# Will this change to a Trainium2 kernel pass its check?

The kernel runs 3 model parts in a row (bertl, mixerl, mpt1b) on the 8 cores of one Trainium2 chip. It is written with Tile and Bass and kept as a source tree under src/, which a build step joins into one file. The check builds it, runs it in the instruction-level simulator with the race detector on, and compares the outputs with a reference. The source before the change passes.

## The change

~~~diff
--- a/src/bertl/attention.py
+++ b/src/bertl/attention.py
@@ -5,6 +5,9 @@
     yield from inproj.queries_keys(k, b)
     yield from inproj.values(k, b)
 def _uses(k, s, names, pairs):
+    names = names + [n for n in sorted(k.used, key=str) if isinstance(n, str)]
+    pairs = sorted({*pairs, *(n for n in k.used if not isinstance(n, str))})
+    k.used.clear()
     for line in (s.pe, s.act, s.dve):
         if line.n:
             s.ends(line.last(), *(k.a[n] for n in names), *(k.a.pairs[i] for i in pairs))
@@ -17,19 +20,22 @@
 def head(k, b):
     names = [f"x{j}" for j in range(5 * b, 5 * b + 5)] + [f"xT{b}", "ident", "wq", "wk", "wv", "cols0", "q", "kk", "v", "bv"]
     with Section(k, f"head{b}") as s:
-        other = iter(())
-        if b:
+        if b == 0:
+            for j in range(5):
+                inproj.flip_tile(k, j)
+            columns_early(k)
+            run(_qkv(k, 0))
+        else:
             other = scores.both(k, 0, ((0, 4), (4, 1)))
+            for j in range(5, 10):
+                inproj.flip_tile(k, j, dve=False)
+                run(other, 1)
+            weave(inproj.queries_keys(k, 1), other, 2)
+            weave(inproj.values(k, 1), other, 1)
+            run(other)
             names += ["part", "row"]
-        for j in range(5 * b, 5 * b + 5):
-            inproj.flip_tile(k, j)
-            if j == 1:
-                columns_early(k)
-            run(other, 2)
-        weave(_qkv(k, b), other)
-        run(other)
         _uses(k, s, names + (["nm"] if b else ["vecs0"]), range(4))
-NAMES = ["q", "kk", "v", "row", "p0", "p1", "p2", "ones"]
+NAMES = ["q", "kk", "v", "row", "ones"]
 NORM = ["ls", "rec"]
 def block0(k):
     with Section(k, "block0") as s:
@@ -37,15 +43,15 @@
         weave(probs.mixed(k, 0, 0, 3, k.a["mixA"], 0), other)
         weave(probs.mixed(k, 0, 3, 2, k.a["mixA"], 3), other)
         run(other)
-        _uses(k, s, NAMES + NORM + ["nm", "part", "ident", "mixA"], range(4))
+        _uses(k, s, NAMES + NORM + ["nm", "part", "ident", "mixA"], [2, 3])
 def tile5(k):
     with Section(k, "tile5") as s:
         run(probs.mixed(k, 1, 0, 1, k.a["mixA"], 5))
-        _uses(k, s, NAMES + NORM + ["mixA"], range(3))
-def group_b(k, steps, last):
+        _uses(k, s, NAMES + NORM + ["mixA"], [2])
+def group_b(k, steps):
     if k.mix_b is None:
         k.mix_b = probs.mixed(k, 1, 1, 4, k.a["mixB"], 0)
     with Section(k, "group_b") as s:
-        run(k.mix_b, None if last else steps)
-        _uses(k, s, NAMES + (NORM + ["mixB"] if last else []), range(3))
+        run(k.mix_b, steps)
+        _uses(k, s, NAMES + ([] if steps else NORM + ["mixB"]), [2])
 
--- a/src/bertl/inproj.py
+++ b/src/bertl/inproj.py
@@ -1,6 +1,6 @@
 from src.bertl.config import COL
 from src.common.ctx import ACT, ALU
-def flip_tile(k, j):
+def flip_tile(k, j, dve=True):
     nc, a, s = k.nc, k.a, k.s
     x, out = a[f"x{j}"], a[f"xT{j // 5}"]
     c = slice(j % 5 * 128, (j % 5 + 1) * 128)
@@ -14,7 +14,7 @@
             mm = nc.tensor.matmul(bank[:, n * 128 : (n + 1) * 128], lhsT=x[:, f::8], rhs=a["ident"][:], start=True, stop=True)
         full = s.pe.mark(mm)
         src, dst = bank.rearrange("p (n t) -> p n t", n=4), out[:, 4 * half : 4 * half + 4, c]
-        if half:
+        if half and dve:
             s.dve.wait(full)
             k.free[i] = s.dve.mark(nc.vector.tensor_copy(out=dst, in_=src))
         else:
--- a/src/bertl/plan.py
+++ b/src/bertl/plan.py
@@ -2,16 +2,25 @@
 PLAN = {
     "part": (4384, (128, 10, 2, 2), F32, 0, 1),
     "bv": (4544, (128, 128), BF, 0, 0),
-    "wo": (34816, (128, 8, 1024), BF, 0, 2),
-    "wu": (51200, (128, 8, 512), BF, 0, 2),
-    "wd": (59392, (128, 4, 1024), BF, 0, 2),
-    "recvA": (86016, (128, 8, 96), BF, 0, 2),
-    "recvB": (87552, (128, 8, 64), BF, 0, 2),
-    "allxA0": (88576, (128, 8, 8, 48), BF, 0, 1),
-    "allxA1": (94720, (128, 8, 8, 48), BF, 0, 1),
-    "allxB": (100864, (128, 8, 8, 64), BF, 0, 2),
+    "wo": (34816, (128, 8, 1024), BF, 0, 1),
+    "hi": (34816, (96, 1024), BF, 2, 3),
+    "lo": (36864, (96, 1024), BF, 2, 3),
+    "hidB": (38912, (128, 4, 4, 128), BF, 3, 4),
+    "wu": (51200, (128, 8, 512), BF, 0, 3),
+    "wd": (59392, (128, 4, 1024), BF, 0, 4),
+    "recvA": (86016, (128, 8, 96), BF, 0, 1),
+    "recvB": (87552, (128, 8, 64), BF, 0, 1),
+    "y0B": (86016, (64, 1024), BF, 4, 4),
+    "allxA0": (88576, (128, 8, 8, 48), BF, 0, 2),
+    "allxA1": (94720, (128, 8, 8, 48), BF, 0, 2),
+    "allxB": (100864, (128, 8, 8, 64), BF, 1, 3),
     "xT0": (129536, (128, 8, 640), BF, 0, 0),
     "xT1": (139776, (128, 8, 640), BF, 0, 0),
+    "s": (133632, (128, 1024), F32, 1, 2),
+    "t": (137728, (128, 1024), F32, 1, 4),
+    "s2": (141824, (128, 1024), F32, 1, 4),
+    "x1TA": (145920, (128, 2, 8, 48), BF, 1, 1),
+    "t2": (145920, (128, 1024), F32, 2, 4),
     "wq": (150016, (128, 8, 128), BF, 0, 0),
     "wk": (152064, (128, 8, 128), BF, 0, 0),
     "wv": (154112, (128, 8, 128), BF, 0, 0),
@@ -23,39 +32,31 @@
     "p0": (168960, (128, 2, 512), BF, 0, 1),
     "p1": (171008, (128, 2, 512), BF, 0, 1),
     "p2": (173056, (128, 2, 512), BF, 0, 1),
+    "p3": (150016, (128, 2, 512), BF, 1, 1),
     "ls": (175104, (128, 512), F32, 0, 1),
     "rec": (177152, (128, 512), F32, 0, 1),
     "mixA": (179200, (128, 8, 96), BF, 0, 1),
     "mixB": (180736, (128, 8, 64), BF, 0, 1),
-    "s": (133632, (128, 1024), F32, 1, 3),
-    "t": (137728, (128, 1024), F32, 1, 3),
-    "s2": (141824, (128, 1024), F32, 1, 3),
-    "t2": (145920, (128, 1024), F32, 1, 3),
-    "hi": (150016, (96, 1024), BF, 1, 2),
-    "lo": (152064, (96, 1024), BF, 1, 2),
-    "x1TA": (154112, (128, 2, 8, 48), BF, 1, 1),
-    "hidB": (156160, (128, 4, 4, 128), BF, 2, 2),
-    "y0B": (176640, (64, 1024), BF, 2, 2),
     "xbA": (183808, (96, 1024), F32, 0, 1),
     "xbB": (187904, (64, 1024), F32, 0, 1),
     "xoA": (192000, (96, 1024), BF, 0, 0),
     "xoB": (194048, (64, 1024), BF, 0, 0),
+    "nrmB": (192000, (64, 1024), BF, 1, 2),
     "nrmA": (196096, (96, 1024), BF, 1, 1),
     "r_bab": (198144, (96, 1024), F32, 0, 2),
-    "x1TB": (202240, (128, 8, 64), BF, 1, 1),
-    "hidA0": (203264, (128, 4, 3, 128), BF, 1, 1),
-    "hidA1": (206336, (128, 4, 3, 128), BF, 1, 1),
-    "y0A": (209408, (96, 1024), BF, 1, 3),
+    "x1TB": (202240, (128, 8, 64), BF, 2, 2),
+    "hidA0": (203264, (128, 4, 3, 128), BF, 2, 2),
+    "hidA1": (206336, (128, 4, 3, 128), BF, 2, 2),
+    "y0A": (209408, (96, 1024), BF, 2, 4),
 }
-PLAN["nrmB"] = (192000, (64, 1024), BF, 1, 1)
 for _i, _n in enumerate(("bo", "ga", "ba", "gm", "bm", "bd")):
-    PLAN["r_" + _n] = (67584 + 2048 * _i, (96, 1024), BF, 0, 3 if _n in ("gm", "bm") else 2)
+    PLAN["r_" + _n] = (67584 + 2048 * _i, (96, 1024), BF, 0, 4 if _n in ("gm", "bm") else 2)
 for _j in range(10):
     PLAN[f"x{_j}"] = (109056 + 2048 * _j, (128, 1024), BF, 0, 0)
 for _j in range(6):
-    PLAN[f"part{_j}"] = (109056 + 2048 * _j, (128, 1024), BF, 1, 2)
-    PLAN[f"rp{_j}"] = (121344 + 2048 * _j, (128, 1024), BF, 1, 2)
+    PLAN[f"part{_j}"] = (109056 + 2048 * _j, (128, 1024), BF, 2, 3)
+    PLAN[f"rp{_j}"] = (121344 + 2048 * _j, (128, 1024), BF, 1, 3)
 for _j in range(4):
-    PLAN[f"part{6 + _j}"] = (160256 + 2048 * _j, (128, 1024), BF, 2, 2)
-    PLAN[f"rp{6 + _j}"] = (168448 + 2048 * _j, (128, 1024), BF, 2, 2)
+    PLAN[f"part{6 + _j}"] = (43008 + 2048 * _j, (128, 1024), BF, 3, 4)
+    PLAN[f"rp{6 + _j}"] = (100864 + 2048 * _j, (128, 1024), BF, 4, 4)
 
--- a/src/bertl/probs.py
+++ b/src/bertl/probs.py
@@ -1,11 +1,12 @@
 from src.common.ctx import ACT, ALU
+LAG = 2
 def mixed(k, b, t0, n, mix, m0):
     nc, a = k.nc, k.a
     w = n * 128
     cols = slice((5 * b + t0) * 128, (5 * b + t0 + n) * 128)
     av, su = a.bank(4)[:, :w], a.bank(5)[:, :w]
     steps = []
-    for r in range(6):
+    for r in range(5 + LAG):
         s = k.s
         if r < 5:
             i = k.pair_turn = (k.pair_turn + 1) % 2
@@ -18,19 +19,21 @@
             for h in range(2):
                 one = slice(64 * h, 64 * h + 1)
                 mm = nc.tensor.matmul(pair[:, h, :w], lhsT=a["ones"][one, :], rhs=a["row"][one, cols], start=False, stop=True)
-            slot = k.p_turn = (k.p_turn + 1) % 3
+            slot = k.p_turn = (k.p_turn + 1) % 4
+            k.used |= {f"p{slot}", i}
             s.act.wait(s.pe.mark(mm), k.p_free[slot])
             e = s.act.mark(nc.scalar.activation(out=a[f"p{slot}"][:, :, :w], in_=pair[:, :, :w], func=ACT.Exp, scale=0.125))
             k.free[2 * i] = k.free[2 * i + 1] = e
             steps.append((e, slot))
-        if r > 0:
-            e, slot = steps[r - 1]
+        if r >= LAG:
+            e, slot = steps[r - LAG]
             p = a[f"p{slot}"]
+            k.used.add(f"p{slot}")
             s.pe.wait(e, k.free[4], k.free[5], k.v_ready[b])
-            for out, lhsT in ((av, a["v"][:, 5 * b + r - 1, :]), (su, a["ones"][:])):
+            for out, lhsT in ((av, a["v"][:, 5 * b + r - LAG, :]), (su, a["ones"][:])):
                 for h in range(2):
                     hp = slice(64 * h, 64 * h + 64)
-                    mm = nc.tensor.matmul(out[hp], lhsT=lhsT[:, hp], rhs=p[:, h, :w], start=r == 1, stop=r == 5)
+                    mm = nc.tensor.matmul(out[hp], lhsT=lhsT[:, hp], rhs=p[:, h, :w], start=r == LAG, stop=r == 4 + LAG)
             k.p_free[slot] = s.pe.mark(mm)
         yield
     s = k.s
--- a/src/common/ctx.py
+++ b/src/common/ctx.py
@@ -11,7 +11,8 @@
         self.a = self.sems = self.stream = self.pid = self.s = None
         self.free = [None] * 8
         self.turns = self.pair_turn = self.p_turn = self.unit = 0
-        self.p_free = [None] * 3
+        self.p_free = [None] * 4
+        self.used = set()
         self.xt_ready, self.qk_ready, self.v_ready, self.row_ready = {}, {}, {}, {}
         self.mix_b = None
 
--- a/src/common/plan.py
+++ b/src/common/plan.py
@@ -1,15 +1,15 @@
 from src.common.ctx import BF, F32
 PLAN = {
-    "ident": (0, (128, 128), BF, 0, 4),
-    "ones": (256, (128, 128), BF, 0, 4),
-    "selA": (1024, (128, 6, 96), BF, 0, 4),
-    "selB": (2176, (128, 4, 64), BF, 0, 4),
-    "s16": (2688, (128, 16), BF, 0, 4),
+    "ident": (0, (128, 128), BF, 0, 5),
+    "ones": (256, (128, 128), BF, 0, 5),
+    "selA": (1024, (128, 6, 96), BF, 0, 5),
+    "selB": (2176, (128, 4, 64), BF, 0, 5),
+    "s16": (2688, (128, 16), BF, 0, 5),
     "vecs0": (2816, (22, 128), BF, 0, 0),
-    "vecs1": (3072, (46, 128), BF, 0, 1),
-    "cols0": (3328, (128, 22), F32, 0, 2),
-    "cols1": (3424, (128, 46), F32, 0, 4),
+    "vecs1": (3072, (46, 128), BF, 0, 2),
+    "cols0": (3328, (128, 22), F32, 0, 3),
+    "cols1": (3424, (128, 46), F32, 0, 5),
 }
 for _i in range(8):
-    PLAN[f"ln{_i}"] = (3616 + 96 * _i, (128, 24), F32, 0, 4)
+    PLAN[f"ln{_i}"] = (3616 + 96 * _i, (128, 24), F32, 0, 5)
 
--- a/src/common/stream.py
+++ b/src/common/stream.py
@@ -1,4 +1,4 @@
-HEAD, BODY = 12, 3
+HEAD, BODY = 12, 4
 class Stream:
     def __init__(self, k):
         self.k, self.n, self.ring = k, 0, None
@@ -16,11 +16,21 @@
             for out, src in parts:
                 (queue or k.nc.sync).dma_start(out=out, in_=src).then_inc(sem, 16)
     def weight(self, tensor, src, c0=0):
+        k, ring = self.k, self.rings[self.ring]
         kt, m = tensor.shape[1], tensor.shape[2]
         rows = src[:, c0 : c0 + m].rearrange("(k p) m -> p k m", p=128)
-        step = max(1, 1024 // m)
-        for i in range(0, kt, step):
-            self.load(tensor, [(tensor[:, i : i + step, :], rows[:, i : i + step, :])])
+        step, at, counts = max(1, 1024 // m), self.turns[self.ring], [0] * len(ring)
+        self.n += 1
+        done = {}
+        with k.tc.tile_critical(name=f"load{self.n}", done=done):
+            for n, i in enumerate(range(0, kt, step)):
+                r = (at + n) % len(ring)
+                if counts[r]:
+                    k.nc.sync.wait_ge(ring[r], counts[r])
+                k.nc.sync.dma_start(out=tensor[:, i : i + step, :], in_=rows[:, i : i + step, :]).then_inc(ring[r], 16)
+                counts[r] += 16
+            done.update({(ring[r], c): [tensor[:]] for r, c in enumerate(counts) if c})
+        self.turns[self.ring] = at + n + 1
     def row(self, tensor, src):
         self.load(tensor, [(tensor[:], src[:].unsqueeze(0).broadcast_to(list(tensor.shape)))])
 
--- a/src/mixerl/plan.py
+++ b/src/mixerl/plan.py
@@ -1,27 +1,27 @@
 from src.common.ctx import BF, F32
 PLAN = {
-    "wtu": (6144, (128, 6, 512), BF, 0, 3),
-    "wtd": (12288, (128, 4, 768), BF, 0, 3),
-    "cwu": (18432, (128, 8, 512), BF, 0, 3),
-    "cwd": (26624, (128, 4, 1024), BF, 0, 3),
-    "r_gt": (79872, (96, 1024), BF, 0, 3),
-    "r_bt": (81920, (96, 1024), BF, 0, 3),
-    "r_bcd": (83968, (96, 1024), BF, 0, 3),
-    "h": (183808, (96, 1024), BF, 2, 2),
-    "ht": (185856, (128, 6, 128), BF, 2, 2),
-    "h1": (187392, (128, 4, 128), BF, 2, 2),
-    "o2": (188416, (128, 6, 128), BF, 2, 2),
-    "ot": (189952, (96, 1024), BF, 2, 2),
-    "x1m": (192000, (96, 1024), F32, 2, 3),
-    "n1": (196096, (96, 1024), BF, 2, 3),
-    "n1T": (203264, (128, 2, 8, 48), BF, 2, 3),
-    "alln0": (88576, (128, 8, 8, 48), BF, 2, 3),
-    "alln1": (94720, (128, 8, 8, 48), BF, 2, 3),
-    "mhid0": (109056, (128, 4, 3, 128), BF, 3, 3),
-    "mhid1": (112128, (128, 4, 3, 128), BF, 3, 3),
-    "y1": (204800, (96, 1024), BF, 3, 4),
+    "wtu": (6144, (128, 6, 512), BF, 0, 4),
+    "wtd": (12288, (128, 4, 768), BF, 0, 4),
+    "cwu": (18432, (128, 8, 512), BF, 0, 4),
+    "cwd": (26624, (128, 4, 1024), BF, 0, 4),
+    "r_gt": (79872, (96, 1024), BF, 0, 4),
+    "r_bt": (81920, (96, 1024), BF, 0, 4),
+    "r_bcd": (83968, (96, 1024), BF, 0, 4),
+    "h": (183808, (96, 1024), BF, 3, 3),
+    "ht": (185856, (128, 6, 128), BF, 2, 3),
+    "h1": (187392, (128, 4, 128), BF, 3, 3),
+    "o2": (188416, (128, 6, 128), BF, 3, 3),
+    "ot": (189952, (96, 1024), BF, 2, 3),
+    "x1m": (192000, (96, 1024), F32, 3, 4),
+    "n1": (196096, (96, 1024), BF, 3, 4),
+    "n1T": (203264, (128, 2, 8, 48), BF, 3, 4),
+    "alln0": (88576, (128, 8, 8, 48), BF, 3, 4),
+    "alln1": (94720, (128, 8, 8, 48), BF, 3, 4),
+    "mhid0": (109056, (128, 4, 3, 128), BF, 4, 4),
+    "mhid1": (112128, (128, 4, 3, 128), BF, 4, 4),
+    "y1": (204800, (96, 1024), BF, 4, 5),
 }
-for _j, _at in enumerate((67584, 69632, 71680, 77824, 131584, 86016)):
-    PLAN[f"mpart{_j}"] = (115200 + 2048 * _j, (128, 1024), BF, 3, 3)
-    PLAN[f"mrp{_j}"] = (_at, (128, 1024), BF, 3, 3)
+for _j, _at in enumerate((67584, 69632, 71680, 77824, 133632, 135680)):
+    PLAN[f"mpart{_j}"] = (115200 + 2048 * _j, (128, 1024), BF, 4, 4)
+    PLAN[f"mrp{_j}"] = (_at, (128, 1024), BF, 3, 4)
 
--- a/src/mpt1b/plan.py
+++ b/src/mpt1b/plan.py
@@ -1,17 +1,17 @@
 from src.common.ctx import BF, F32
 PLAN = {
-    "palln": (127488, (128, 8, 8, 32), BF, 3, 4),
-    "phT": (88576, (128, 16, 256), BF, 4, 4),
-    "phid": (96768, (128, 8, 2, 128), BF, 4, 4),
-    "pn": (117248, (96, 1024), BF, 4, 4),
-    "pnT": (119296, (128, 8, 32), BF, 4, 4),
+    "palln": (127488, (128, 8, 8, 32), BF, 4, 5),
+    "phT": (88576, (128, 16, 256), BF, 5, 5),
+    "phid": (96768, (128, 8, 2, 128), BF, 5, 5),
+    "pn": (117248, (96, 1024), BF, 5, 5),
+    "pnT": (119296, (128, 8, 32), BF, 5, 5),
 }
 for _i in range(4):
-    PLAN[f"pwd{_i}"] = (34816 + 8192 * _i, (128, 8, 512), BF, 3, 4)
+    PLAN[f"pwd{_i}"] = (34816 + 8192 * _i, (128, 8, 512), BF, 5, 5)
 for _i in range(2):
-    PLAN[f"pwu{_i}"] = (150016 + 16384 * _i, (128, 16, 512), BF, 3, 4)
+    PLAN[f"pwu{_i}"] = (150016 + 16384 * _i, (128, 16, 512), BF, 2, 5)
 for _i in range(8):
-    PLAN[f"prp{_i}"] = (100864 + 1024 * _i, (128, 512), BF, 3, 4)
-    PLAN[f"ppart{_i}"] = (109056 + 1024 * _i, (128, 512), BF, 4, 4)
-    PLAN[f"y2_{_i}"] = (67584 + 1024 * _i, (16, 512), BF, 4, 4)
+    PLAN[f"prp{_i}"] = (100864 + 1024 * _i, (128, 512), BF, 5, 5)
+    PLAN[f"ppart{_i}"] = (109056 + 1024 * _i, (128, 512), BF, 5, 5)
+    PLAN[f"y2_{_i}"] = (67584 + 1024 * _i, (16, 512), BF, 5, 5)
 
--- a/src/schedule.py
+++ b/src/schedule.py
@@ -19,7 +19,8 @@
     k = Ctx(tc, ins, outs)
     k.a = Arena(tc.nc, plan_of([plan.PLAN, bertl_plan.PLAN, mixerl_plan.PLAN, mpt1b_plan.PLAN]))
     k.sems, k.stream = Sems(tc), stream.Stream(k)
-    k.every = [tc.nc.dram_tensor(f"every{i}", list(o.shape), BF) for i, o in enumerate(outs)]
+    k.every = [tc.nc.dram_tensor(f"every{i}", list(o.shape), BF) for i, o in enumerate(outs[:2])]
+    k.pieces = [tc.nc.dram_tensor(f"piece{i}", [128, 512], BF) for i in range(len(PIECES))]
     with tc.manual_schedule():
         tc.nc.scalar.preload_act_table_set("natural_log_exp_and_others")
         consts.matrices(k)
@@ -42,6 +43,9 @@
 def rows_out(k, link, i, first, last, src):
     dst = k.every[i][128 * first : 128 * last, :].rearrange("(j r q) c -> j r q c", r=8, q=16)
     link.gather(dst, src, "R (j q) c -> S j R q c", q=16)
+def copy_out(k, i, tiles):
+    for j in tiles:
+        k.nc.sync.dma_start(out=k.outs[i][128 * j : 128 * j + 128, :], in_=k.every[i][128 * j : 128 * j + 128, :])
 def first_link(k):
     a = k.a
     with Link(k, "attention", 4, [a[n][:] for n in ("recvA", "recvB", "allxA0", "allxA1")]) as link:
@@ -52,9 +56,9 @@
         attention.block0(k)
         attention.tile5(k)
         link.scatter(a["recvA"][:], a["mixA"][:], "R p S t -> S p R t")
-        attention.group_b(k, 3, False)
+        attention.group_b(k, 4)
         rows.out_proj(k, "A")
-        attention.group_b(k, None, True)
+        attention.group_b(k, None)
         k.nc.scalar.preload_act_table_set("gelu_apprx_tanh_and_others")
         link.scatter(a["recvB"][:], a["mixB"][:], "R p S t -> S p R t")
         rows.flip(k, "A")
@@ -91,6 +95,7 @@
             up(k, "wu", "allxB", "hidB", m, "bertl")
         for j in (6, 7):
             mlp.down(k, a["wd"], a["hidB"], j - 6, a[f"part{j}"])
+        mpt1b_loads.up(k)
         tokens.up(k)
         tokens.down(k)
         link.scatter(a["ot"][:], a["o2"][:], "R (S q) j c -> S (j q) (R c)", S=8, q=16)
@@ -112,6 +117,8 @@
         for c in range(2):
             for m in range(4):
                 up(k, "cwu", f"alln{c}", f"mhid{c}", m, "mixerl")
+            if c == 0:
+                copy_out(k, 0, range(6))
             for j in range(3 * c, 3 * c + 3):
                 mlp.down(k, a["cwd"], a[f"mhid{c}"], j % 3, a[f"mpart{j}"])
                 send_part(k, link, f"mrp{j}", f"mpart{j}")
@@ -119,14 +126,14 @@
                     rows.add_up(k, "B", [6, 7, 8, 9])
                     rows.second_norm(k, "B")
                     rows_out(k, link, 0, 6, 10, a["y0B"][:])
-                    mpt1b_loads.up(k)
+                if j == 3:
+                    copy_out(k, 0, range(6, 10))
         channels.finish(k, 0)
         mpt1b_rows.norm(k)
         channels.finish(k, 1)
-        k.nc.sync.dma_start(out=k.outs[0][:, :], in_=k.every[0][:, :])
 def fourth_link(k):
     a = k.a
-    every = [k.every[1][:, :], *(k.every[2][128 * g : 128 * g + 128, 512 * n : 512 * n + 512] for g, n in PIECES)]
+    every = [k.every[1][:, :], *(p[:, :] for p in k.pieces)]
     with Link(k, "mpt", 18, [a[n][:] for n in ("palln", *(f"prp{i}" for i in range(8)))] + every) as link:
         mpt1b_rows.flip(k)
         link.gather(a["palln"][:], a["pnT"][:], "R p k t -> S p R k t")
@@ -134,7 +141,7 @@
         rows_out(k, link, 1, 0, 6, a["y1"][:])
         for m in range(8):
             mlp.up(k, a[f"pwu{m // 4}"], a["phT"], a["phid"], m, None, 0, wm=m % 4)
-        k.nc.sync.dma_start(out=k.outs[1][:, :], in_=k.every[1][:, :])
+        copy_out(k, 1, range(6))
         for i, (g, n) in enumerate(PIECES):
             mlp.down(k, a[f"pwd{n}"], a["phid"], g, a[f"ppart{i}"])
             link.scatter(a[f"prp{i}"][:], a[f"ppart{i}"][:], "R (S x) n -> S (R x) n", S=8)
@@ -144,8 +151,7 @@
             finish_piece(k, link, i)
 def finish_piece(k, link, i):
     g, n = PIECES[i]
-    at = k.every[2][128 * g : 128 * g + 128, 512 * n : 512 * n + 512]
     mpt1b_rows.finish(k, i)
-    link.gather(at.rearrange("(j r q) c -> j r q c", r=8, q=8), k.a[f"y2_{i}"][:], "R (j q) c -> S j R q c", q=8)
-    k.nc.sync.dma_start(out=k.outs[2][128 * g : 128 * g + 128, 512 * n : 512 * n + 512], in_=at)
+    link.gather(k.pieces[i][:, :].rearrange("(j r q) c -> j r q c", r=8, q=8), k.a[f"y2_{i}"][:], "R (j q) c -> S j R q c", q=8)
+    k.nc.sync.dma_start(out=k.outs[2][128 * g : 128 * g + 128, 512 * n : 512 * n + 512], in_=k.pieces[i][:, :])
 
~~~

## Review

The diff moves the call mpt1b_loads.up in src/schedule.py from the third link to an earlier one and shifts many plan phases by one. Which sections and links does src/schedule.py run, in what order, and where do the loads and gathers stand today?

~~~text
$ cat -n src/schedule.py | sed -n '1,80p'
1	from src.bertl import attention, rows
2	from src.bertl import config as bertl
3	from src.bertl import loads as bertl_loads
4	from src.bertl import plan as bertl_plan
5	from src.common import consts, mlp, plan, stream
6	from src.common.arena import Arena, plan_of
7	from src.common.ctx import BF, Ctx
8	from src.common.exchange import Link
9	from src.common.section import Sems
10	from src.mixerl import channels, tokens
11	from src.mixerl import config as mixerl
12	from src.mixerl import loads as mixerl_loads
13	from src.mixerl import plan as mixerl_plan
14	from src.mpt1b import loads as mpt1b_loads
15	from src.mpt1b import plan as mpt1b_plan
16	from src.mpt1b import rows as mpt1b_rows
17	from src.mpt1b.config import LAG, PIECES
18	def run(tc, ins, outs):
19	    k = Ctx(tc, ins, outs)
20	    k.a = Arena(tc.nc, plan_of([plan.PLAN, bertl_plan.PLAN, mixerl_plan.PLAN, mpt1b_plan.PLAN]))
21	    k.sems, k.stream = Sems(tc), stream.Stream(k)
22	    k.every = [tc.nc.dram_tensor(f"every{i}", list(o.shape), BF) for i, o in enumerate(outs)]
23	    with tc.manual_schedule():
24	        tc.nc.scalar.preload_act_table_set("natural_log_exp_and_others")
25	        consts.matrices(k)
26	        bertl_loads.head(k)
27	        k.pid = tc.nc.sync.partition_id()
28	        bertl_loads.own_rows(k)
29	        k.stream.use(stream.BODY)
30	        bertl_loads.rest(k)
31	        bertl_loads.vectors(k, "vecs1", mixerl.VECS)
32	        mixerl_loads.weights(k)
33	        first_link(k)
34	        second_link(k)
35	        third_link(k)
36	        fourth_link(k)
37	def up(k, w, x, hid, m, layer):
38	    cols, col = ("cols0", bertl.COL["b_up"]) if layer == "bertl" else ("cols1", mixerl.COL["b_c0up"])
39	    mlp.up(k, k.a[w], k.a[x], k.a[hid], m, k.a[cols], col)
40	def send_part(k, link, dst, src):
41	    link.scatter(k.a[dst][:], k.a[src][:], "R (S q) n -> S (R q) n", S=8)
42	def rows_out(k, link, i, first, last, src):
43	    dst = k.every[i][128 * first : 128 * last, :].rearrange("(j r q) c -> j r q c", r=8, q=16)
44	    link.gather(dst, src, "R (j q) c -> S j R q c", q=16)
45	def first_link(k):
46	    a = k.a
47	    with Link(k, "attention", 4, [a[n][:] for n in ("recvA", "recvB", "allxA0", "allxA1")]) as link:
48	        attention.head(k, 0)
49	        attention.head(k, 1)
50	        rows.residual(k)
51	        rows.biases(k)
52	        attention.block0(k)
53	        attention.tile5(k)
54	        link.scatter(a["recvA"][:], a["mixA"][:], "R p S t -> S p R t")
55	        attention.group_b(k, 3, False)
56	        rows.out_proj(k, "A")
57	        attention.group_b(k, None, True)
58	        k.nc.scalar.preload_act_table_set("gelu_apprx_tanh_and_others")
59	        link.scatter(a["recvB"][:], a["mixB"][:], "R p S t -> S p R t")
60	        rows.flip(k, "A")
61	        for c in range(2):
62	            link.gather(a[f"allxA{c}"][:], a["x1TA"][:, c], "R p k t -> S p R k t")
63	def second_link(k):
64	    a = k.a
65	    with Link(k, "tokens", 9, [a["allxB"][:], *(a[f"rp{j}"][:] for j in range(6)), a["ht"][:], a["ot"][:]]) as link:
66	        rows.out_proj(k, "B")
67	        for m in range(4):
68	            up(k, "wu", "allxA0", "hidA0", m, "bertl")
69	        rows.flip(k, "B")
70	        link.gather(a["allxB"][:], a["x1TB"][:], "R p k t -> S p R k t")
71	        consts.columns(k, "vecs1", "cols1", 5)
72	        rows.keep(k, "A")
73	        for j in range(3):
74	            mlp.down(k, a["wd"], a["hidA0"], j, a[f"part{j}"])
75	            send_part(k, link, f"rp{j}", f"part{j}")
76	        for m in range(4):
77	            up(k, "wu", "allxA1", "hidA1", m, "bertl")
78	        rows.add_up(k, "A", [0, 1, 2], residual=True)
79	        for j in range(3, 6):
80	            mlp.down(k, a["wd"], a["hidA1"], j - 3, a[f"part{j}"])
~~~

Lines 45-80 show the first two links with their landing tiles, and the preload of gelu at line 58; the rest was cut off at 80. Which tiles do the third and fourth links receive, and what stands between mpt1b_loads.up and their gathers?

~~~text
$ cat -n src/schedule.py | sed -n '80,151p'
80	            mlp.down(k, a["wd"], a["hidA1"], j - 3, a[f"part{j}"])
81	            send_part(k, link, f"rp{j}", f"part{j}")
82	        rows.keep(k, "B")
83	        up(k, "wu", "allxB", "hidB", 0, "bertl")
84	        rows.add_up(k, "A", [3, 4])
85	        up(k, "wu", "allxB", "hidB", 1, "bertl")
86	        rows.add_up(k, "A", [5])
87	        rows.second_norm(k, "A")
88	        tokens.norm(k)
89	        link.scatter(a["ht"][:], a["h"][:], "R (j q) (S c) -> S (R q) j c", S=8, q=16)
90	        for m in range(2, 4):
91	            up(k, "wu", "allxB", "hidB", m, "bertl")
92	        for j in (6, 7):
93	            mlp.down(k, a["wd"], a["hidB"], j - 6, a[f"part{j}"])
94	        tokens.up(k)
95	        tokens.down(k)
96	        link.scatter(a["ot"][:], a["o2"][:], "R (S q) j c -> S (j q) (R c)", S=8, q=16)
97	        mlp.down(k, a["wd"], a["hidB"], 2, a["part8"])
98	        channels.norm(k)
99	def third_link(k):
100	    a = k.a
101	    outs = [a[n][:] for n in ("alln0", "alln1", *(f"mrp{j}" for j in range(6)), *(f"rp{j}" for j in range(6, 10)))]
102	    with Link(k, "channels", 14, [*outs, k.every[0][0:768, :], k.every[0][768:1280, :]]) as link:
103	        channels.flip(k)
104	        for c in range(2):
105	            link.gather(a[f"alln{c}"][:], a["n1T"][:, c], "R p k t -> S p R k t")
106	        channels.keep(k)
107	        mlp.down(k, a["wd"], a["hidB"], 3, a["part9"])
108	        mpt1b_loads.down(k)
109	        for j in range(6, 10):
110	            send_part(k, link, f"rp{j}", f"part{j}")
111	        rows_out(k, link, 0, 0, 6, a["y0A"][:])
112	        for c in range(2):
113	            for m in range(4):
114	                up(k, "cwu", f"alln{c}", f"mhid{c}", m, "mixerl")
115	            for j in range(3 * c, 3 * c + 3):
116	                mlp.down(k, a["cwd"], a[f"mhid{c}"], j % 3, a[f"mpart{j}"])
117	                send_part(k, link, f"mrp{j}", f"mpart{j}")
118	                if j == 0:
119	                    rows.add_up(k, "B", [6, 7, 8, 9])
120	                    rows.second_norm(k, "B")
121	                    rows_out(k, link, 0, 6, 10, a["y0B"][:])
122	                    mpt1b_loads.up(k)
123	        channels.finish(k, 0)
124	        mpt1b_rows.norm(k)
125	        channels.finish(k, 1)
126	        k.nc.sync.dma_start(out=k.outs[0][:, :], in_=k.every[0][:, :])
127	def fourth_link(k):
128	    a = k.a
129	    every = [k.every[1][:, :], *(k.every[2][128 * g : 128 * g + 128, 512 * n : 512 * n + 512] for g, n in PIECES)]
130	    with Link(k, "mpt", 18, [a[n][:] for n in ("palln", *(f"prp{i}" for i in range(8)))] + every) as link:
131	        mpt1b_rows.flip(k)
132	        link.gather(a["palln"][:], a["pnT"][:], "R p k t -> S p R k t")
133	        mpt1b_rows.gains(k)
134	        rows_out(k, link, 1, 0, 6, a["y1"][:])
135	        for m in range(8):
136	            mlp.up(k, a[f"pwu{m // 4}"], a["phT"], a["phid"], m, None, 0, wm=m % 4)
137	        k.nc.sync.dma_start(out=k.outs[1][:, :], in_=k.every[1][:, :])
138	        for i, (g, n) in enumerate(PIECES):
139	            mlp.down(k, a[f"pwd{n}"], a["phid"], g, a[f"ppart{i}"])
140	            link.scatter(a[f"prp{i}"][:], a[f"ppart{i}"][:], "R (S x) n -> S (R x) n", S=8)
141	            if i >= LAG:
142	                finish_piece(k, link, i - LAG)
143	        for i in range(len(PIECES) - LAG, len(PIECES)):
144	            finish_piece(k, link, i)
145	def finish_piece(k, link, i):
146	    g, n = PIECES[i]
147	    at = k.every[2][128 * g : 128 * g + 128, 512 * n : 512 * n + 512]
148	    mpt1b_rows.finish(k, i)
149	    link.gather(at.rearrange("(j r q) c -> j r q c", r=8, q=8), k.a[f"y2_{i}"][:], "R (j q) c -> S j R q c", q=8)
150	    k.nc.sync.dma_start(out=k.outs[2][128 * g : 128 * g + 128, 512 * n : 512 * n + 512], in_=at)
~~~

In src/schedule.py lines 20-21 build Arena and Sems, and lines 47, 65, 102 and 130 open a Link; their memory and ordering bear on the plan hunks. Where are those classes and semaphores set up in src/common, by file and line?

~~~text
$ grep -rnE '^class |^def |^    def |tile_critical|alloc_sem|\.rings|PIECES =|LAG =' src/common
src/common/flip.py:2:def flip_rows(k, src, rows, pair, out, cols, gain, bias, *after):
src/common/section.py:1:class Line:
src/common/section.py:2:    def __init__(self, section, eng, sem):
src/common/section.py:4:    def mark(self, inst):
src/common/section.py:8:    def wait(self, *marks):
src/common/section.py:13:    def last(self):
src/common/section.py:15:class Sems:
src/common/section.py:16:    def __init__(self, tc):
src/common/section.py:18:        self.sets = [{n: tc.alloc_semaphore(f"{n}_{i}") for n in names} for i in range(3)]
src/common/section.py:20:    def take(self):
src/common/section.py:23:class Section:
src/common/section.py:24:    def __init__(self, k, name):
src/common/section.py:26:    def __enter__(self):
src/common/section.py:34:        self.guard = self.k.tc.tile_critical(name=self.name, done=self.done)
src/common/section.py:37:    def ends(self, mark, *tensors):
src/common/section.py:40:    def __exit__(self, *exc):
src/common/ctx.py:8:class Ctx:
src/common/ctx.py:9:    def __init__(self, tc, ins, outs):
src/common/arena.py:5:def plan_of(layers):
src/common/arena.py:12:def check(plan):
src/common/arena.py:26:class Arena:
src/common/arena.py:27:    def __init__(self, nc, plan):
src/common/arena.py:31:    def __getitem__(self, name):
src/common/arena.py:36:    def bank(self, i):
src/common/stream.py:2:class Stream:
src/common/stream.py:3:    def __init__(self, k):
src/common/stream.py:5:        self.rings = {n: [k.tc.alloc_semaphore(f"load{n}_{i}") for i in range(n)] for n in (HEAD, BODY)}
src/common/stream.py:8:    def use(self, ring):
src/common/stream.py:10:    def load(self, tensor, parts, queue=None):
src/common/stream.py:11:        k, ring = self.k, self.rings[self.ring]
src/common/stream.py:15:        with k.tc.tile_critical(name=f"load{self.n}", done={(sem, 16 * len(parts)): [tensor[:]]}):
src/common/stream.py:18:    def weight(self, tensor, src, c0=0):
src/common/stream.py:24:    def row(self, tensor, src):
src/common/mlp.py:3:def _pair(k):
src/common/mlp.py:6:def up(k, w, x, hid, m, cols, col, wm=None):
src/common/mlp.py:22:def down(k, w, hid, j, part):
src/common/order.py:2:def run(steps, n=None):
src/common/order.py:8:def weave(steps, other, ratio=1):
src/common/consts.py:3:def matrices(k):
src/common/consts.py:24:def columns(k, vecs, cols, bank):
(51 lines in all)
~~~

Line 122 holds mpt1b_loads.up inside the j == 0 branch, behind the scatters of rp6-rp9 and mrp0 and ahead of those of mrp1-mrp5. Hazards to settle: overlapping plan tiles, weight loads on ring semaphores, blocked Sync order, p slots 4. The printed grep lines hold nothing of src/common/exchange.py, which line 8 of src/schedule.py imports, so: how does Link order its scatters and its tiles?

~~~text
$ cat -n src/common/exchange.py | sed -n '1,70p'
1	from src.common import layout
2	class Link:
3	    def __init__(self, k, name, sends, outs):
4	        self.k, self.name, self.n = k, name, 0
5	        self.guard = k.tc.collective(replica_groups=layout.GROUPS, shared_outs=outs, sems=sends)
6	    def __enter__(self):
7	        self.cc = self.guard.__enter__()
8	        self.k.link = self
9	        return self
10	    def __exit__(self, *exc):
11	        assert exc[0] or self.n == len(self.cc.sems), (self.name, self.n)
12	        return self.guard.__exit__(*exc)
13	    def _send(self, out, in_, **word):
14	        sem = self.cc.sems[self.n]
15	        self.n += 1
16	        inc = self.cc.remote_dma_broadcast_einops(out, in_, remote_sem=sem, **word)
17	        self.cc.wait_inc(sem, inc, acquire=[out])
18	    def scatter(self, out, in_, pattern, **sizes):
19	        self._send(out, in_, rearrange=pattern, sizes=sizes or None)
20	    def gather(self, out, in_, pattern, **sizes):
21	        self._send(out, in_, repeat=pattern, sizes=sizes or None)
~~~

Line 5 of src/common/exchange.py passes the landing buffers to tc.collective as shared_outs, and lines 14-17 count each send on its own semaphore. The diff moves hundreds of offsets and phases: what does src/common/arena.py check of phases, and does it make overlapping tensors known to Tile?

~~~text
$ cat -n src/common/arena.py | sed -n '1,60p'
1	from src.common.ctx import BF, F32
2	BASE = 16512
3	SIZE = 212800
4	BYTES = {BF: 2, F32: 4}
5	def plan_of(layers):
6	    plan = {}
7	    for rows in layers:
8	        for name, row in rows.items():
9	            assert name not in plan, name
10	            plan[name] = row
11	    return plan
12	def check(plan):
13	    spans = []
14	    for name, (off, shape, dt, first, last) in plan.items():
15	        size = BYTES[dt]
16	        for n in shape[1:]:
17	            size *= n
18	        assert off % 32 == 0 and off + size <= SIZE, (name, off, size)
19	        spans.append((off, off + size, first, last, name))
20	    spans.sort()
21	    for i, (lo, hi, first, last, name) in enumerate(spans):
22	        for lo2, hi2, first2, last2, name2 in spans[i + 1 :]:
23	            if lo2 >= hi:
24	                break
25	            assert last < first2 or last2 < first, f"{name} [{lo}, {hi}) and {name2} [{lo2}, {hi2}) share bytes in one phase"
26	class Arena:
27	    def __init__(self, nc, plan):
28	        check(plan)
29	        self.nc, self.plan, self.placed = nc, plan, {}
30	        self.pairs = [nc.alloc_psum_tensor(f"pair{i}", [128, 2, 512], F32) for i in range(4)]
31	    def __getitem__(self, name):
32	        if name not in self.placed:
33	            off, shape, dt, _, _ = self.plan[name]
34	            self.placed[name] = self.nc.alloc_sbuf_tensor_at(name, list(shape), dt, offset=BASE + off)
35	        return self.placed[name]
36	    def bank(self, i):
37	        return self.pairs[i // 2][:, i % 2, :]
~~~

Line 25 of src/common/arena.py asserts on declared phases and line 34 allocates at a fixed offset, so src/schedule.py line 108, unchanged, matters: pwd tiles now claim phase 5 while part6 to part9 lie at 43008. What do mpt1b_loads.down and up load?

~~~text
$ grep -rnE 'pwd|pwu|^def |^from' src/mpt1b
src/mpt1b/rows.py:1:from src.common import norms
src/mpt1b/rows.py:2:from src.common.ctx import ACT, ALU
src/mpt1b/rows.py:3:from src.common.section import Section
src/mpt1b/rows.py:4:from src.mixerl.config import COL
src/mpt1b/rows.py:5:from src.mpt1b.config import EPS, PIECES
src/mpt1b/rows.py:6:def norm(k):
src/mpt1b/rows.py:14:def flip(k):
src/mpt1b/rows.py:30:def gains(k):
src/mpt1b/rows.py:42:def finish(k, i):
src/mpt1b/plan.py:1:from src.common.ctx import BF, F32
src/mpt1b/plan.py:10:    PLAN[f"pwd{_i}"] = (34816 + 8192 * _i, (128, 8, 512), BF, 3, 4)
src/mpt1b/plan.py:12:    PLAN[f"pwu{_i}"] = (150016 + 16384 * _i, (128, 16, 512), BF, 3, 4)
src/mpt1b/loads.py:1:def down(k):
src/mpt1b/loads.py:3:        k.stream.weight(k.a[f"pwd{i}"], k.ins["mpt1b_w_down"], 512 * i)
src/mpt1b/loads.py:4:def up(k):
src/mpt1b/loads.py:6:        k.stream.weight(k.a[f"pwu{i}"], k.ins["mpt1b_w_up"], 512 * i)
~~~

The loop at loads.py lines 1-3 feeds pwd tiles to k.stream.weight; with plan line 10, pwd1 starts at 34816 + 8192 = 43008, the diff's new offset of part6. What does the library's documentation say of tensors placed over one another and later reads of the older one?

~~~text
$ grep -rnE 'alloc_sbuf_tensor_at|overlapp|another tensor|stale|share bytes|same bytes|def tile_critical|def collective' docs
(library or docs, not printed)
~~~

In docs, 02-tile.md lines 154-160 hold alias and critical-section rules for sections with done=: if alloc_sbuf_tensor_at placed two tensors on shared bytes under different names, Tile orders their accesses, at section edges and between sections, as if they overlapped in one tensor. What do these lines say of done declarations and of semaphores reused by Stream.weight?

~~~text
$ cat -n docs/trainium-docs/programming-models/02-tile.md | sed -n '140,176p'
(library or docs, not printed)
~~~

Line 154 orders such aliases as one tensor at section edges and between sections, and by line 157 a constant wait_ge in a body on a listed semaphore is raised by what that semaphore had counted when the section began, so Stream.weight's ring reuse is likely covered. pwd1 before part6's scatter stays open. How do the library's simulator stubs treat a read of bytes last written through another tensor?

~~~text
$ grep -rnE '[Uu]ninitiali[sz]ed|unwritten|another tensor|other tensor'"'"'s|stale (read|data|bytes)|belongs? to another|now holds|overwritten by|last written (by|through)' lib/concourse
(library or docs, not printed)
~~~

Lines 453-465 of bass_interp_rust.pyi, found by that grep, say that, with check_uninitialized_reads on (its default), a read that meets unwritten bytes or those of another tensor raises. The earlier grep on src/mpt1b hid line 2 of loads.py. Does the loop over i in down reach pwd1?

~~~text
$ cat -n src/mpt1b/loads.py | sed -n '1,6p'
1	def down(k):
2	    for i in range(4):
3	        k.stream.weight(k.a[f"pwd{i}"], k.ins["mpt1b_w_down"], 512 * i)
4	def up(k):
5	    for i in range(2):
6	        k.stream.weight(k.a[f"pwu{i}"], k.ins["mpt1b_w_up"], 512 * i)
~~~

Line 2 runs i over 0 to 3, so pwd1 is loaded, and lines 108-110 place that before the scatters. Still open are hi and lo, moved onto wo at 34816, the p slots and the section marks. Where does src/ use them, and where are out_proj's reads of wo?

~~~text
$ grep -rnE 'a\["(hi|lo|wo|t2|wd)"\]|"hi"|"lo"|x1T\{|p_free|a\.pairs|part\[:|out=part|def (out_proj|flip|keep|add_up|second_norm|down|mixed|_uses|both)' src
src/mpt1b/rows.py:14:def flip(k):
src/mpt1b/rows.py:18:            bank = a.pairs[2][:, half, :256]
src/mpt1b/rows.py:28:            s.ends(e, a["pnT"], a.pairs[2])
src/mpt1b/rows.py:54:        s.ends(e, a[f"y2_{i}"], a.pairs[2 + i % 4 // 2])
src/mpt1b/loads.py:1:def down(k):
src/bertl/inproj.py:3:def flip_tile(k, j):
src/bertl/probs.py:2:def mixed(k, b, t0, n, mix, m0):
src/bertl/probs.py:12:            pair = a.pairs[i]
src/bertl/probs.py:22:            s.act.wait(s.pe.mark(mm), k.p_free[slot])
src/bertl/probs.py:34:            k.p_free[slot] = s.pe.mark(mm)
src/bertl/probs.py:37:    s.act.wait(k.p_free[slot])
src/bertl/probs.py:41:    s.dve.wait(e, k.p_free[slot])
src/bertl/rows.py:19:def out_proj(k, g):
src/bertl/rows.py:26:            c, bank = slice(n * 512, (n + 1) * 512), a.pairs[pair][:rows, n, :]
src/bertl/rows.py:28:                mm = nc.tensor.matmul(bank, lhsT=a["recv" + g][:, r, :], rhs=a["wo"][:, r, c], start=r == 0, stop=r == 7)
src/bertl/rows.py:37:        s.ends(full, a["recv" + g], a["wo"])
src/bertl/rows.py:38:        s.ends(m, a.pairs[pair], a["xb" + g], a[sn], a[f"ln{i}"], a["nrm" + g])
src/bertl/rows.py:39:def flip(k, g):
src/bertl/rows.py:47:            s.ends(m, x1T, a.pairs[pair], a["cols0"])
src/bertl/rows.py:49:def keep(k, g):
src/bertl/rows.py:59:            hi = s.act.mark(k.nc.scalar.copy(out=a["hi"][:], in_=x))
src/bertl/rows.py:61:            m = s.dve.mark(k.nc.vector.tensor_tensor(out=a["lo"][:], in0=x, in1=a["hi"][:], op=ALU.subtract))
src/bertl/rows.py:62:            s.ends(m, a["hi"], a["lo"])
src/bertl/rows.py:64:def add_up(k, g, js, residual=False):
src/bertl/rows.py:68:    first = [] if g == "B" else [(a["ident"][:rows, :rows], "hi"), (a["ident"][:rows, :rows], "lo")]
src/bertl/rows.py:72:            c, bank = slice(n * 512, (n + 1) * 512), a.pairs[pair][:rows, n, :]
src/bertl/rows.py:74:                start = src == ("hi" if g == "A" else f"rp{tiles[0]}")
src/bertl/rows.py:77:        s.ends(m, a.pairs[pair], *(a[src] for _, src in parts))
src/bertl/rows.py:82:def second_norm(k, g):
src/bertl/rows.py:91:            src = a.pairs[pair][:rows, n, :]
src/bertl/rows.py:98:        src = a.pairs[pair][:rows].rearrange("p n c -> p (n c)") if g == "A" else a[sn][:rows]
src/bertl/rows.py:100:        s.ends(m, a.pairs[pair], ln, a[tn], y0, a["r_gm"], a["r_bm"], *([a[sn]] if g == "B" else []))
src/bertl/plan.py:34:    "hi": (150016, (96, 1024), BF, 1, 2),
src/bertl/plan.py:35:    "lo": (152064, (96, 1024), BF, 1, 2),
src/bertl/attention.py:7:def _uses(k, s, names, pairs):
src/bertl/attention.py:10:            s.ends(line.last(), *(k.a[n] for n in names), *(k.a.pairs[i] for i in pairs))
src/bertl/scores.py:32:def both(k, b, parts):
src/bertl/loads.py:27:    stream.weight(a["wo"], ins["bertl_w_o"])
src/bertl/loads.py:31:    stream.weight(a["wd"], ins["bertl_w_down"])
src/schedule.py:74:            mlp.down(k, a["wd"], a["hidA0"], j, a[f"part{j}"])
(62 lines in all)
~~~

hi and lo are written in rows.keep, called at schedule.py line 72, behind out_proj B's wo reads at line 66, so Tile's alias rule orders that pair. Left open are four p slots and LAG 2. Which waits in src/bertl/probs.py guard a pair bank and a p slot before reuse?

~~~text
$ cat -n src/bertl/probs.py | sed -n '1,48p'
1	from src.common.ctx import ACT, ALU
2	def mixed(k, b, t0, n, mix, m0):
3	    nc, a = k.nc, k.a
4	    w = n * 128
5	    cols = slice((5 * b + t0) * 128, (5 * b + t0 + n) * 128)
6	    av, su = a.bank(4)[:, :w], a.bank(5)[:, :w]
7	    steps = []
8	    for r in range(6):
9	        s = k.s
10	        if r < 5:
11	            i = k.pair_turn = (k.pair_turn + 1) % 2
12	            pair = a.pairs[i]
13	            keys = slice((5 * b + r) * 128, (5 * b + r + 1) * 128)
14	            s.pe.wait(k.free[2 * i], k.row_ready[b])
15	            for h in range(2):
16	                hp = slice(64 * h, 64 * h + 64)
17	                nc.tensor.matmul(pair[:, h, :w], lhsT=a["kk"][hp, keys], rhs=a["q"][hp, cols], start=True, stop=False)
18	            for h in range(2):
19	                one = slice(64 * h, 64 * h + 1)
20	                mm = nc.tensor.matmul(pair[:, h, :w], lhsT=a["ones"][one, :], rhs=a["row"][one, cols], start=False, stop=True)
21	            slot = k.p_turn = (k.p_turn + 1) % 3
22	            s.act.wait(s.pe.mark(mm), k.p_free[slot])
23	            e = s.act.mark(nc.scalar.activation(out=a[f"p{slot}"][:, :, :w], in_=pair[:, :, :w], func=ACT.Exp, scale=0.125))
24	            k.free[2 * i] = k.free[2 * i + 1] = e
25	            steps.append((e, slot))
26	        if r > 0:
27	            e, slot = steps[r - 1]
28	            p = a[f"p{slot}"]
29	            s.pe.wait(e, k.free[4], k.free[5], k.v_ready[b])
30	            for out, lhsT in ((av, a["v"][:, 5 * b + r - 1, :]), (su, a["ones"][:])):
31	                for h in range(2):
32	                    hp = slice(64 * h, 64 * h + 64)
33	                    mm = nc.tensor.matmul(out[hp], lhsT=lhsT[:, hp], rhs=p[:, h, :w], start=r == 1, stop=r == 5)
34	            k.p_free[slot] = s.pe.mark(mm)
35	        yield
36	    s = k.s
37	    s.act.wait(k.p_free[slot])
38	    k.free[5] = s.act.mark(nc.scalar.activation(out=a["ls"][:, :w], in_=su, func=ACT.Ln))
39	    s.act.wait(k.free[5], k.free[4])
40	    e = s.act.mark(nc.scalar.activation(out=a["rec"][:, :w], in_=a["ls"][:, :w], func=ACT.Exp, scale=-1.0))
41	    s.dve.wait(e, k.p_free[slot])
42	    view = "p (j s q) -> p j s q"
43	    out = mix[:].rearrange("p s (j q) -> p j s q", q=16)[:, m0 : m0 + n]
44	    k.free[4] = s.dve.mark(nc.vector.tensor_tensor(
45	        out=out, in0=av.rearrange(view, s=8, q=16), in1=a["rec"][:, :w].rearrange(view, s=8, q=16), op=ALU.mult,
46	    ))
47	    yield
~~~

Lines 14 and 22 of src/bertl/probs.py wait for the pair bank's exp and the slot's last matmul, so four slots are likely guarded too; src/common/section.py stays unread. The pwd1 overwrite of part6 to part9 is the hazard that weighs most. Does the check report a bad read at those scatters?

## Verdict

1. The change moves part6-part9 from 160256 to 43008 + 2048*j (j = 0-3), so they end at 51200, in phases 3-4. It also declares pwd0-pwd3 as phase 5, leaving their offsets alone.
2. pwd1 starts at 34816 + 8192 = 43008 and holds 8*512*2 = 8192 bytes: exactly the same bytes. Before, the tiles lay apart. Now arena.py line 25 accepts the pair because the declared phases differ; Arena places by offset and uses no phase.
3. No hunk moves schedule.py line 108: mpt1b_loads.down loads all four pwd tiles (loads.py lines 2-3) before lines 109-110 scatter part6-part9. By the alias rule above, the load likely follows the writes of the parts and the scatters follow the load. No race is likely, but the scatters read bytes last written through pwd1. The simulator stub says that such a read raises while check_uninitialized_reads is on, its default.
4. Closed: hi and lo over wo: rows.keep at line 72 follows out_proj B at line 66. Ring counts in weight: in a section with done=, Tile raises a constant wait_ge on a listed semaphore by what it had counted when the section began. Slots p0-p3: probs.py lines 14 and 22 wait for bank and slot.
5. Open: the section marks through k.used, since section.py was not read, and the Sync order of the earlier pwu loads. A failure there is likely less certain than step 3.

Forecast: bad read.

## The check

~~~text
tile_stack_bertl_mixerl_mpt1b.py: 31 modules, 1109 lines
E   concourse.bass_interp.WorkerFailure: Worker process crashed during simulation: 1 (exit code 1), 2 (exit code 1), 3 (exit code 1), 6 (exit code 1), 7 (exit code 1)
E   Worker 1 raised RuntimeError: Attempt to read data for sbuf tensor timed_kernel/part6_1722 (id: 104) accessed memory that's potentially conflicting with
E     - timed_kernel/pwd1_1995 (debug: Some(OpDebugInfo(OpDebugInfoData { op_name: None, tensorizer_id: None, filename: Some("tile_stack_bertl_mixerl_mpt1b.py"), lineno: Some(55), bass_funcname: Some("common_arena__Arena.__getitem__"), kernel_name: Some("test_tile_stack_bertl_mixerl_mpt1b:timed_kernel"), 
E    [len(self.mem_ids) = 172]
E   caused by RuntimeError: in instruction I-2028: OpDebugInfo(OpDebugInfoData { op_name: None, tensorizer_id: None, filename: Some("tile_stack_bertl_mixerl_mpt1b.py"), lineno: Some(87), bass_funcname: Some("common_exchange__Link._send"), kernel_name: Some("test_tile_stack_bertl_mixerl_mpt1b:timed_kernel"), 
E   (The other workers' errors are in this exception's `raised`, and on stderr.)
1 failed
~~~

## Finding the cause

The check showed a bad read of part6 against pwd1, raised in Link._send on worker 1, with workers 2, 3, 6 and 7 also listed. Do the errors in check.log name other tensors or other instructions besides this pair?

~~~text
$ grep -rnE 'raised |RuntimeError|potentially conflicting|timed_kernel/(part|pwd|rp|hid|wo)' check.log
17:RuntimeError: in instruction I-2028: OpDebugInfo(OpDebugInfoData { op_name: None, tensorizer_id: None, filename: Some("tile_stack_bertl_mixerl_mpt1b.py"), lineno: Some(87), bass_funcname: Some("common_exchange__Link._send"), kernel_name: Some("test_tile_stack_bertl_mixerl_mpt1b:tim
33:RuntimeError: Attempt to read data for sbuf tensor timed_kernel/part6_1722 (id: 104) accessed memory that's potentially conflicting with
37:RuntimeError: in instruction I-2028: OpDebugInfo(OpDebugInfoData { op_name: None, tensorizer_id: None, filename: Some("tile_stack_bertl_mixerl_mpt1b.py"), lineno: Some(87), bass_funcname: Some("common_exchange__Link._send"), kernel_name: Some("test_tile_stack_bertl_mixerl_mpt1b:tim
53:RuntimeError: Attempt to read data for sbuf tensor timed_kernel/part6_1722 (id: 104) accessed memory that's potentially conflicting with
57:RuntimeError: in instruction I-2028: OpDebugInfo(OpDebugInfoData { op_name: None, tensorizer_id: None, filename: Some("tile_stack_bertl_mixerl_mpt1b.py"), lineno: Some(87), bass_funcname: Some("common_exchange__Link._send"), kernel_name: Some("test_tile_stack_bertl_mixerl_mpt1b:tim
73:RuntimeError: Attempt to read data for sbuf tensor timed_kernel/part6_1722 (id: 104) accessed memory that's potentially conflicting with
77:RuntimeError: in instruction I-2028: OpDebugInfo(OpDebugInfoData { op_name: None, tensorizer_id: None, filename: Some("tile_stack_bertl_mixerl_mpt1b.py"), lineno: Some(87), bass_funcname: Some("common_exchange__Link._send"), kernel_name: Some("test_tile_stack_bertl_mixerl_mpt1b:tim
93:RuntimeError: Attempt to read data for sbuf tensor timed_kernel/part6_1722 (id: 104) accessed memory that's potentially conflicting with
97:RuntimeError: in instruction I-2028: OpDebugInfo(OpDebugInfoData { op_name: None, tensorizer_id: None, filename: Some("tile_stack_bertl_mixerl_mpt1b.py"), lineno: Some(87), bass_funcname: Some("common_exchange__Link._send"), kernel_name: Some("test_tile_stack_bertl_mixerl_mpt1b:tim
113:RuntimeError: Attempt to read data for sbuf tensor timed_kernel/part6_1722 (id: 104) accessed memory that's potentially conflicting with
130:E   Worker 1 raised RuntimeError: Attempt to read data for sbuf tensor timed_kernel/part6_1722 (id: 104) accessed memory that's potentially conflicting with
131:E     - timed_kernel/pwd1_1995 (debug: Some(OpDebugInfo(OpDebugInfoData { op_name: None, tensorizer_id: None, filename: Some("tile_stack_bertl_mixerl_mpt1b.py"), lineno: Some(55), bass_funcname: Some("common_arena__Arena.__getitem__"), kernel_name: Some("test_tile_stack_bertl_mixe
[cut]
~~~

The message puts the faulty read in Link._send, so the source of a scatter must be released before pwd1 may land. In lib/concourse/tile.py, where does the collective context say when a remote send has finished reading its source and what later writers wait for?

~~~text
$ grep -rnE 'def (collective|wait_inc|remote_dma_broadcast_einops|remote_dma_broadcast)|class TileCollectiveContext|in_ (is|has been) read|source|local_sem|sent' lib/concourse/tile.py
(library or docs, not printed)
~~~

The printed read errors in check.log all name part6; pwd1 is printed at line 131 alone, and the listing is cut. In lib/concourse/tile.py, lines 632-636 tell what counts a send's completion with and without a local_sem. Without a local_sem, what holds a later write to a source such as part6?

~~~text
$ cat -n lib/concourse/tile.py | sed -n '626,700p'
(library or docs, not printed)
~~~

The error likely stands at the first scatter of schedule.py lines 114-115 after the change. Which statements now surround mpt1b_loads.down in third_link, and where do the sends of part6 to part9, rows_out and copy_out follow?

~~~text
$ cat -n src/schedule.py | sed -n '94,152p'
94	        for m in range(2, 4):
95	            up(k, "wu", "allxB", "hidB", m, "bertl")
96	        for j in (6, 7):
97	            mlp.down(k, a["wd"], a["hidB"], j - 6, a[f"part{j}"])
98	        mpt1b_loads.up(k)
99	        tokens.up(k)
100	        tokens.down(k)
101	        link.scatter(a["ot"][:], a["o2"][:], "R (S q) j c -> S (j q) (R c)", S=8, q=16)
102	        mlp.down(k, a["wd"], a["hidB"], 2, a["part8"])
103	        channels.norm(k)
104	def third_link(k):
105	    a = k.a
106	    outs = [a[n][:] for n in ("alln0", "alln1", *(f"mrp{j}" for j in range(6)), *(f"rp{j}" for j in range(6, 10)))]
107	    with Link(k, "channels", 14, [*outs, k.every[0][0:768, :], k.every[0][768:1280, :]]) as link:
108	        channels.flip(k)
109	        for c in range(2):
110	            link.gather(a[f"alln{c}"][:], a["n1T"][:, c], "R p k t -> S p R k t")
111	        channels.keep(k)
112	        mlp.down(k, a["wd"], a["hidB"], 3, a["part9"])
113	        mpt1b_loads.down(k)
114	        for j in range(6, 10):
115	            send_part(k, link, f"rp{j}", f"part{j}")
116	        rows_out(k, link, 0, 0, 6, a["y0A"][:])
117	        for c in range(2):
118	            for m in range(4):
119	                up(k, "cwu", f"alln{c}", f"mhid{c}", m, "mixerl")
120	            if c == 0:
121	                copy_out(k, 0, range(6))
122	            for j in range(3 * c, 3 * c + 3):
123	                mlp.down(k, a["cwd"], a[f"mhid{c}"], j % 3, a[f"mpart{j}"])
124	                send_part(k, link, f"mrp{j}", f"mpart{j}")
125	                if j == 0:
126	                    rows.add_up(k, "B", [6, 7, 8, 9])
127	                    rows.second_norm(k, "B")
128	                    rows_out(k, link, 0, 6, 10, a["y0B"][:])
129	                if j == 3:
130	                    copy_out(k, 0, range(6, 10))
131	        channels.finish(k, 0)
132	        mpt1b_rows.norm(k)
133	        channels.finish(k, 1)
134	def fourth_link(k):
135	    a = k.a
136	    every = [k.every[1][:, :], *(p[:, :] for p in k.pieces)]
137	    with Link(k, "mpt", 18, [a[n][:] for n in ("palln", *(f"prp{i}" for i in range(8)))] + every) as link:
138	        mpt1b_rows.flip(k)
139	        link.gather(a["palln"][:], a["pnT"][:], "R p k t -> S p R k t")
140	        mpt1b_rows.gains(k)
141	        rows_out(k, link, 1, 0, 6, a["y1"][:])
142	        for m in range(8):
143	            mlp.up(k, a[f"pwu{m // 4}"], a["phT"], a["phid"], m, None, 0, wm=m % 4)
144	        copy_out(k, 1, range(6))
145	        for i, (g, n) in enumerate(PIECES):
146	            mlp.down(k, a[f"pwd{n}"], a["phid"], g, a[f"ppart{i}"])
147	            link.scatter(a[f"prp{i}"][:], a[f"ppart{i}"][:], "R (S x) n -> S (R x) n", S=8)
148	            if i >= LAG:
149	                finish_piece(k, link, i - LAG)
150	        for i in range(len(PIECES) - LAG, len(PIECES)):
151	            finish_piece(k, link, i)
152	def finish_piece(k, link, i):
~~~

Lines 632-640 of lib/concourse/tile.py showed that a send without local_sem gets one of Tile's own completion semaphores, so Tile likely tracks that its source was read. Lines 112-115 of src/schedule.py show the load between part9's writer and the scatters. Does putting the load behind the scatters cure the read?

The message names a read of part6 that meets pwd1, in an instruction of Link._send. The plan hunk of src/bertl/plan.py puts part6 to part9 at 43008 + 2048*j, ending at 51200; pwd1 starts at 34816 + 8192 = 43008 and holds 8*512*2 = 8192 bytes, the same span. In src/schedule.py, line 113 still loads pwd0 to pwd3 before lines 114-115 scatter part6 to part9. So pwd1's load stands between the writes of the parts and the scatters, which then meet pwd1's bytes. The new offset of part6 to part9, declared as phases 3-4 against pwd's 5, set it off, because the call at line 113 stood before the scatters at lines 114-115 that read part6 to part9.

~~~diff
--- a/src/schedule.py
+++ b/src/schedule.py
@@ -110,9 +110,9 @@
             link.gather(a[f"alln{c}"][:], a["n1T"][:, c], "R p k t -> S p R k t")
         channels.keep(k)
         mlp.down(k, a["wd"], a["hidB"], 3, a["part9"])
-        mpt1b_loads.down(k)
         for j in range(6, 10):
             send_part(k, link, f"rp{j}", f"part{j}")
+        mpt1b_loads.down(k)
         rows_out(k, link, 0, 0, 6, a["y0A"][:])
         for c in range(2):
             for m in range(4):
~~~

The check likely passes: the scatters read part6 to part9 while those bytes are still theirs, and the pwd1 load then waits for the sends' completion. The bytes of pwd0, pwd2 and pwd3 have likely had their last older readers by line 112. What remains uncertain is the unread section marks.

~~~text
tile_stack_bertl_mixerl_mpt1b.py: 31 modules, 1109 lines
Relative error of output 0 in the simulator: 3.111e-03
Relative error of output 1 in the simulator: 4.534e-03
Relative error of output 2 in the simulator: 5.281e-03
1 passed
~~~

The fix was run again with one part left out at a time (lines of the changed kernel):
- src/schedule.py:113: needed; without it: E   concourse.bass_interp.WorkerFailure: Worker process crashed during simulation: 2 (exit code 1), 3 (exit code 1), 5 (exit code 1), 6 (exit code 1), 7 (exit code 1), 8 (exit code 1)
- src/schedule.py:116: needed; without it: E   concourse.bass_interp.WorkerFailure: Worker process crashed during simulation: 1 (exit code 1), 2 (exit code 1), 3 (exit code 1), 4 (exit code 1), 5 (exit code 1), 6 (exit code 1), 7 (exit code 1)

## Why

The change to src/bertl/plan.py places part6 to part9 at 43008 to 51200, exactly the bytes of pwd1 in src/mpt1b/plan.py. The assert in src/common/arena.py accepted the overlap because the declared phases differ (3-4 against 5). In third_link of src/schedule.py, mpt1b_loads.down still stood between the writes of the parts and their scatters. The check stopped in Link._send on a read of part6 that met pwd1. With only that call moved behind the scatters, the check passed. The patch moved the loads of all four pwd tiles, and the runs do not separate them; the message names pwd1.

In these runs, loading pwd1 before the scatters held while the parts lay elsewhere, failed once they shared its bytes, and with the bytes shared the load behind the scatters held.

Read before the verdict: src/schedule.py:1-80, src/schedule.py:80-151, src/common/exchange.py:1-70, src/common/arena.py:1-60, docs/trainium-docs/programming-models/02-tile.md:140-176, src/mpt1b/loads.py:1-6, src/bertl/probs.py:1-48.
